# Will this change to a Trainium2 kernel pass its check?

The kernel runs 3 model parts in a row (ast, sdxl, stablelm) on the 8 cores of one Trainium2 chip. It is written with Tile and Bass and kept as a source tree under src/, which a build step joins into one file. The check builds it, runs it in the instruction-level simulator with the race detector on, and compares the outputs with a reference. The source before the change passes.

## The change

~~~diff
--- a/src/ast/plan.py
+++ b/src/ast/plan.py
@@ -9,7 +9,7 @@
 def layer(i):
     a = f"a{i}"
     before, early = (("setup", "setup"), ("a0.sum", "a0.mnorm"))[i]
-    first, attn, mlp = (("setup", "a0.qkv", "a0.qkv"), ("a0.qkv", "a0.up", "a1.qkv"))[i]
+    first, attn, mlp = (("setup", "a0.qkv", "a0.qkv"), ("a0.qkv", "a1.qkv", "a1.qkv"))[i]
     return [
         Buffer(f"{a}.wqkv", [PART, cfg.COLS, 6 * HEAD], BF16, first, f"{a}.qkv"),
         Buffer(f"{a}.wof", [HEAD, CORES, cfg.WIDTH], BF16, attn, f"{a}.out"),
--- a/src/ast/weights.py
+++ b/src/ast/weights.py
@@ -25,10 +25,11 @@
 class Vectors:
     def __init__(self, env):
         self.env = env
-        self.first, self.rest = Columns(env, "a1st", FIRST_COLUMNS), Columns(env, "a", COLUMNS, env.nc.gpsimd)
+        self.first, self.rest = Columns(env, "a1st", FIRST_COLUMNS), Columns(env, "a", COLUMNS)
     def load_first(self):
         for name in ("g_a", "b_a"):
             self.first.add(name, (self.env.ins[f"ast_{name}"].rearrange("l (k p) -> (l k) p", p=PART), 0))
+        self.first.start(self.env.nc.sync)
         self.first.turn()
     def load(self):
         env, pair = self.env, split(self.env)
@@ -40,6 +41,7 @@
         self.rest.add("b_up", (env.ins["ast_b_up"].rearrange("l (k p) -> (l k) p", p=PART), 0))
         env.nc.gpsimd.dma_start(out=env.tile("a.bo")[:], in_=env.ins["ast_b_o"][:, :][None])
         env.nc.gpsimd.dma_start(out=env.tile("a.bdown")[:], in_=env.ins["ast_b_down"][:, :][None])
+        self.rest.start(env.nc.gpsimd)
         self.rest.turn()
     def col(self, name, index=0, parts=slice(0, PART)):
         return (self.first if name in self.first.at else self.rest).col(name, index, parts)
--- a/src/common/columns.py
+++ b/src/common/columns.py
@@ -6,15 +6,19 @@
         Buffer(f"{tag}.cols", [PART, count], F32, first, last),
     ]
 class Columns:
-    def __init__(self, env, tag, count, queue=None):
-        self.env, self.tag, self.count, self.at, self.used = env, tag, count, {}, 0
-        self.queue = queue or env.nc.sync
+    def __init__(self, env, tag, count):
+        self.env, self.tag, self.count, self.at, self.used, self.loads = env, tag, count, {}, 0, []
     def add(self, name, *pieces):
         self.at[name] = self.used
         rows = pieces[0][0].shape[0]
         for view, start in pieces:
-            self.queue.dma_start(out=self.env.tile(f"{self.tag}.rows")[self.used : self.used + rows, start : start + view.shape[1]], in_=view)
+            place = self.env.tile(f"{self.tag}.rows")[self.used : self.used + rows, start : start + view.shape[1]]
+            self.loads.append((place, view))
         self.used += rows
+        assert self.used <= self.count
+    def start(self, queue):
+        for place, view in self.loads:
+            queue.dma_start(out=place, in_=view)
     def turn(self):
         env, nc = self.env, self.env.nc
         assert self.used == self.count, (self.tag, self.used)
--- a/src/schedule.py
+++ b/src/schedule.py
@@ -1,7 +1,7 @@
 STAGES = (
     ["setup", "a0.norm", "a.vectors", "a0.qkv", "a0.attn", "s.vectors", "l.vectors", "a0.out", "a0.mnorm", "a0.up", "a0.down", "s.columns", "a0.sum"]
-    + ["a1.norm", "s.memory", "a1.qkv", "a1.attn", "a1.out", "a1.mnorm", "a1.up", "a1.down", "l.tables", "s.heads", "a1.sum"]
-    + ["s.norm", "s.qkv", "s.attn", "s.out", "a.publish", "s.cross", "s.cout", "s.mnorm", "s.up", "s.down", "s.sum"]
+    + ["a1.norm", "s.memory", "a1.qkv", "a1.attn", "a1.out", "a1.mnorm", "a1.up", "a1.down", "l.tables", "a1.sum"]
+    + ["s.norm", "s.heads", "s.qkv", "s.attn", "s.out", "a.publish", "s.cross", "s.cout", "s.mnorm", "s.up", "s.down", "s.sum"]
     + ["l.norm", "s.publish", "l.qkv", "l.attn", "l.out", "l.end"]
 )
 FIRST, LAST = STAGES[0], STAGES[-1]
--- a/src/sdxl/weights.py
+++ b/src/sdxl/weights.py
@@ -32,6 +32,6 @@
         env = self.env
         for name in ("g_a", "b_a", "g_c", "b_c", "g_m", "b_m", "b_gate", "b_up"):
             self.add(name, (env.ins[f"sdxl_{name}"].rearrange("(k p) -> k p", p=PART), 0))
-        for name in ("bo", "bco", "bdown"):
-            env.nc.sync.dma_start(out=env.tile(f"s.{name}")[:], in_=env.ins[f"sdxl_b_{name[1:]}"][None, :])
+        rows = [(env.tile(f"s.{name}")[:], env.ins[f"sdxl_b_{name[1:]}"][None, :]) for name in ("bo", "bco", "bdown")]
+        env.stream.load("s_vectors", self.loads + rows, env.stream.signals)
 
--- a/src/stablelm/causal.py
+++ b/src/stablelm/causal.py
@@ -15,7 +15,7 @@
         self.s.matmul(out, lhs, rhs, True, False, needs)
         return self.s.matmul(out[:, at : at + size], self.ident[:size, :size], self.mask[:size, kind, :size], False, True, mark=True)
     def score(self, i, b):
-        s, (at, size), bank = self.s, ROWS[b], b % 2
+        s, (at, size), bank = self.s, ROWS[b], b % 2 if i < 2 else 0
         out = self.banks.flat(bank)[:size, : at + size]
         q, k = self.env.tile("q")[:, i, at : at + size], self.env.tile("k")[:, i, : at + size]
         made = self.masked(out, q, k, at, 0, (self.ready["q", i], self.ready["k", i], *self.banks.needs(bank)))
@@ -26,7 +26,7 @@
         column = i % 2 * len(ROWS) + b
         return self.env.tile(f"neg{i // 2}")[:, column : column + 1]
     def turn(self, i):
-        s, bank = self.s, 6 + i % 2
+        s, bank = self.s, 1
         row, needs = self.banks.flat(bank)[:1, :N], (self.least[i], *self.banks.needs(bank))
         for b, (at, size) in enumerate(ROWS):
             turned = s.matmul(row[:, at : at + size], self.least_of(i, b)[:size], self.ident[:size, :size], needs=needs, mark=b == len(ROWS) - 1)
@@ -66,14 +66,17 @@
     def run(self):
         n = len(self.outs)
         self.turn(0)
+        self.turn(1)
         for i in range(n):
             self.weigh(i)
-            if i:
-                self.divide(i - 1)
-            if i + 2 < n:
-                self.scores(i + 2)
+            if i == 0:
+                continue
+            if i + 1 < n:
+                self.scores(i + 1)
+            self.sum(i - 1)
             if i + 1 < n:
                 self.turn(i + 1)
-            self.sum(i)
+            self.divide(i - 1)
+        self.sum(n - 1)
         self.divide(n - 1)
 
--- a/src/stablelm/layer.py
+++ b/src/stablelm/layer.py
@@ -5,7 +5,7 @@
     return attention.follow(env, cols, (env.tile("s.x")[:], env.tile("y1")[:, : env.tile("s.x").shape[1]]))
 def stages(env, cols):
     return {
-        "l.vectors": lambda: (rotary.load(env), cols.load()),
+        "l.vectors": lambda: cols.load(),
         "l.tables": lambda: rotary.tables(env, cols),
         "l.norm": lambda: (attention.gather(env), attention.share(env)),
         "l.qkv": lambda: attention.attend(env, cols),
--- a/src/stablelm/rotary.py
+++ b/src/stablelm/rotary.py
@@ -14,19 +14,21 @@
             table[j, PART + low] = table[j, PART + high] = 1.0
         table[head + cfg.TURNED : head + HEAD, 2 * PART] = 1.0
     return table
-def load(env):
-    nc = env.nc
-    nc.sync.dma_start(out=env.tile("l.raw")[:], in_=nc.inline_tensor(constants(), name="rotary_table")[:, :])
+def sources(env):
+    table = env.nc.inline_tensor
     upper = np.triu(np.full((PART, PART), NEVER, np.float32), 1)
-    masks = nc.inline_tensor(np.stack([upper, upper.T], 1), name="causal_table")
-    nc.sync.dma_start(out=env.tile("l.masks")[:], in_=masks[:, :, :])
     odd = np.zeros((SHARD, WINDOW + PART), np.float32)
     for i in range(cfg.SENT):
         odd[2 * i + 1, EARLIEST + i] = 1.0
-    nc.sync.dma_start(out=env.tile("l.odd.raw")[:], in_=nc.inline_tensor(odd, name="odd_table")[:, :])
+    loads = [
+        (env.tile("l.raw")[:], table(constants(), name="rotary_table")[:, :]),
+        (env.tile("l.masks")[:], table(np.stack([upper, upper.T], 1), name="causal_table")[:, :, :]),
+        (env.tile("l.odd.raw")[:], table(odd, name="odd_table")[:, :]),
+    ]
     for i, name in enumerate(("cos", "sin")):
         for b, (at, size) in enumerate(blocks(cfg.TOKENS, PART)):
-            nc.sync.dma_start(out=env.tile("l.angles")[:size, i, b, :], in_=env.ins[f"stablelm_{name}"][at : at + size, :])
+            loads.append((env.tile("l.angles")[:size, i, b, :], env.ins[f"stablelm_{name}"][at : at + size, :]))
+    return loads
 def tables(env, cols):
     cols.turn()
     nc, angles, turned, raw = env.nc, env.tile("l.angles"), env.tile("l.turned"), env.tile("l.raw")
--- a/src/stablelm/weights.py
+++ b/src/stablelm/weights.py
@@ -1,6 +1,6 @@
 from src.common.columns import Columns
 from src.common.shapes import HEAD, PART
-from src.stablelm import config as cfg
+from src.stablelm import config as cfg, rotary
 from src.stablelm.plan import COLUMNS
 BY_BLOCK = "(k p) c -> p k c"
 def qkv(env):
@@ -15,5 +15,6 @@
         env = self.env
         for name in ("g_a", "b_a", "b_k", "b_q", "b_v"):
             self.add(name, (env.ins[f"stablelm_{name}"].rearrange("(k p) -> k p", p=PART), 0))
+        env.stream.load("l_vectors", self.loads + rotary.sources(env), env.stream.signals)
 assert cfg.MINE == 4 * HEAD
 
~~~

## Review

The change touches plan.py buffer lifetimes, Columns loading, the stage order, a stream load with signals, and StableLM causal banks. The first question is which files src/ holds, so that the setters of memory, semaphores and queues can be located.

~~~text
$ wc -l src/*
     1 src/NAME
    58 src/ast/attention.py
    22 src/ast/config.py
    25 src/ast/layer.py
    33 src/ast/mlp.py
    40 src/ast/plan.py
    46 src/ast/weights.py
   206 src/build.py
    52 src/common/arena.py
    19 src/common/banks.py
    26 src/common/columns.py
    24 src/common/consts.py
    14 src/common/env.py
    44 src/common/exchange.py
    53 src/common/follow.py
    30 src/common/gathered.py
    42 src/common/heads.py
    20 src/common/matmul.py
    42 src/common/mlp.py
    46 src/common/norm.py
    28 src/common/products.py
     4 src/common/project.py
     9 src/common/publish.py
    34 src/common/qkv.py
    22 src/common/rows.py
    70 src/common/section.py
    18 src/common/shapes.py
    54 src/common/shares.py
    32 src/common/softmax.py
    18 src/common/stream.py
   100 src/common/units.py
    47 src/main.py
    16 src/schedule.py
    54 src/sdxl/attention.py
    22 src/sdxl/config.py
    79 src/sdxl/cross.py
    33 src/sdxl/layer.py
    29 src/sdxl/memory.py
    33 src/sdxl/mlp.py
    58 src/sdxl/plan.py
    36 src/sdxl/weights.py
    56 src/stablelm/attention.py
    78 src/stablelm/causal.py
    16 src/stablelm/config.py
    15 src/stablelm/layer.py
    40 src/stablelm/plan.py
    62 src/stablelm/project.py
    46 src/stablelm/rotary.py
    18 src/stablelm/weights.py
  1970 total
~~~

The listing showed 48 Python files, with stream.py of 18 lines and section.py of 70 lines in src/common. The next question is how Stream loads tensors, and which semaphores its load call uses and waits on.

~~~text
$ cat -n src/common/stream.py | sed -n '1,18p'
1	RING = 8
2	class Stream:
3	    def __init__(self, env):
4	        self.env, self.turn, self.signals = env, 0, 0
5	        self.ring = [env.tc.alloc_semaphore(f"stream{i}") for i in range(RING)]
6	        self.go = env.tc.alloc_semaphore("stream_go")
7	    def signal(self):
8	        self.env.nc.tensor.sem_inc(self.go, 1)
9	        self.signals += 1
10	    def load(self, name, loads, behind):
11	        queue, arrived = self.env.nc.sync, self.ring[self.turn % RING]
12	        self.turn += 1
13	        tiles = {view.tensor.name: self.env.arena.by_tensor[view.tensor.name] for view, _ in loads}
14	        with self.env.tc.tile_critical(name="load_" + name, done={(arrived, 16 * len(loads)): [t[:] for t in tiles.values()]}):
15	            if behind:
16	                queue.wait_ge(self.go, behind)
17	            for view, source in loads:
18	                queue.dma_start(out=view, in_=source).then_inc(arrived, 16)
~~~

The file sizes put causal.py at 78 lines. The question is which banks score, turn, sum and divide use before the change, and which events each of them waits on.

~~~text
$ cat -n src/stablelm/causal.py | sed -n '1,78p'
1	from src.common.shapes import ACT, ALU, AXIS, HEAD, PART
2	from src.stablelm import config as cfg
3	from src.stablelm.plan import ROWS
4	N = cfg.TOKENS
5	LATE = 256
6	class Heads:
7	    def __init__(self, s, banks, ready, outs):
8	        self.s, self.env, self.banks, self.ready, self.outs = s, s.env, banks, ready, outs
9	        self.mask, self.ident = s.env.tile("l.mask"), s.env.tile("ident")
10	        self.least, self.row, self.weighed, self.summed, self.mixed = {}, {}, {}, {}, {}
11	    def work(self, name, i):
12	        return self.env.tile(f"{name}{i % 2}")
13	    def masked(self, out, lhs, rhs, at, kind, needs):
14	        size = out.shape[0]
15	        self.s.matmul(out, lhs, rhs, True, False, needs)
16	        return self.s.matmul(out[:, at : at + size], self.ident[:size, :size], self.mask[:size, kind, :size], False, True, mark=True)
17	    def score(self, i, b):
18	        s, (at, size), bank = self.s, ROWS[b], b % 2
19	        out = self.banks.flat(bank)[:size, : at + size]
20	        q, k = self.env.tile("q")[:, i, at : at + size], self.env.tile("k")[:, i, : at + size]
21	        made = self.masked(out, q, k, at, 0, (self.ready["q", i], self.ready["k", i], *self.banks.needs(bank)))
22	        neg = self.least_of(i, b)[:size]
23	        self.least[i] = s.do("dve", self.env.nc.vector.tensor_reduce, out=neg, in_=out, axis=AXIS.X, op=ALU.max, negate=True, needs=(made,))
24	        self.banks.release(bank, 1, self.least[i])
25	    def least_of(self, i, b):
26	        column = i % 2 * len(ROWS) + b
27	        return self.env.tile(f"neg{i // 2}")[:, column : column + 1]
28	    def turn(self, i):
29	        s, bank = self.s, 6 + i % 2
30	        row, needs = self.banks.flat(bank)[:1, :N], (self.least[i], *self.banks.needs(bank))
31	        for b, (at, size) in enumerate(ROWS):
32	            turned = s.matmul(row[:, at : at + size], self.least_of(i, b)[:size], self.ident[:size, :size], needs=needs, mark=b == len(ROWS) - 1)
33	        self.row[i] = s.do("dve", self.env.nc.vector.tensor_copy, self.env.tile("q")[HEAD : HEAD + 1, i, :N], row, needs=(turned,))
34	        self.banks.release(bank, 1, self.row[i])
35	    def place(self, i, b):
36	        first = 2 + i % 2 * 2
37	        return (first, 0) if b == 0 else (first + 1, (b - 1) * LATE)
38	    def weigh(self, i):
39	        s, weights, outs, made = self.s, self.work("weights", i), [], []
40	        for b, (at, size) in enumerate(ROWS):
41	            bank, column = self.place(i, b)
42	            outs.append(self.banks.flat(bank)[:size, column : column + N - at])
43	            needs = (self.row[i], *(self.banks.needs(bank) if column == 0 else ()))
44	            made.append(self.masked(outs[b], self.env.tile("k")[:, i, at : at + size], self.env.tile("q")[:, i, at:N], 0, 1, needs))
45	        for b, (at, size) in enumerate(ROWS):
46	            needs = (made[0] if b == 0 else made[-1], self.summed.get(i - 2))
47	            token = s.do("act", self.env.nc.scalar.activation, weights[:size, b, at:N], outs[b], ACT.Exp, needs=needs)
48	            self.weighed[i, b] = token
49	        for b in range(len(ROWS)):
50	            self.banks.release(self.place(i, b)[0], 1, token)
51	    def sum(self, i):
52	        s, weights, bank = self.s, self.work("weights", i), 6 + i % 2
53	        for b, (at, size) in enumerate(ROWS):
54	            needs = (self.weighed[i, b], self.ready["v", i // 2], *(self.banks.needs(bank) if b == 0 else ()))
55	            last = b == len(ROWS) - 1
56	            self.summed[i] = s.matmul(self.banks.flat(bank)[:, at:N], self.env.tile("v")[:size, b, i, :], weights[:size, b, at:N], b == 0, last, needs, last)
57	    def divide(self, i):
58	        s, nc, rinv, sums = self.s, self.env.nc, self.work("rinv", i)[:, :N], self.banks.flat(6 + i % 2)
59	        log = s.do("act", nc.scalar.activation, rinv, sums[HEAD:, :N], ACT.Ln, needs=(self.summed[i], self.mixed.get(i - 2)))
60	        inverse = s.do("act", nc.scalar.activation, rinv, rinv, ACT.Exp, scale=-1.0, needs=(log,))
61	        self.mixed[i] = s.do("dve", nc.vector.tensor_tensor, out=self.outs[i], in0=sums[:HEAD, :N], in1=rinv, op=ALU.mult, needs=(inverse,))
62	        self.banks.release(6 + i % 2, 1, self.mixed[i], inverse)
63	    def scores(self, i):
64	        for b in range(len(ROWS)):
65	            self.score(i, b)
66	    def run(self):
67	        n = len(self.outs)
68	        self.turn(0)
69	        for i in range(n):
70	            self.weigh(i)
71	            if i:
72	                self.divide(i - 1)
73	            if i + 2 < n:
74	                self.scores(i + 2)
75	            if i + 1 < n:
76	                self.turn(i + 1)
77	            self.sum(i)
78	        self.divide(n - 1)
~~~

The file sizes put the banks helper into 19 lines of banks.py. The question is how many PSUM banks it hands out and what its needs call returns for a bank that was used earlier.

~~~text
$ cat -n src/common/banks.py | sed -n '1,19p'
1	from src.common.shapes import F32, PART
2	TILES = ((0, 2), (2, 2), (4, 2), (6, 2))
3	COLUMNS = 512
4	class Banks:
5	    def __init__(self, env):
6	        self.tiles = [(first, count, env.arena.banks(first, [PART, count, COLUMNS], F32)) for first, count in TILES]
7	        self.free = [()] * 8
8	    def view(self, bank, count=1):
9	        for first, n, tile in self.tiles:
10	            if first <= bank and bank + count <= first + n:
11	                return tile[:, bank - first : bank - first + count, :]
12	        raise AssertionError((bank, count))
13	    def flat(self, bank):
14	        return self.view(bank)[:, 0, :]
15	    def needs(self, bank, count=1):
16	        return [token for i in range(bank, bank + count) for token in self.free[i]]
17	    def release(self, bank, count, *tokens):
18	        for i in range(bank, bank + count):
19	            self.free[i] = tokens
~~~

The file sizes put the section helper into 70 lines of section.py, and the causal code in the change calls a matmul with needs and mark. The question is how marks and waits are counted between engines in a section.

~~~text
$ cat -n src/common/section.py | sed -n '1,70p'
1	ENGINES = ("pe", "act", "dve", "pool")
2	class Token:
3	    def __init__(self, engine, value):
4	        self.engine, self.value = engine, value
5	class Semaphores:
6	    def __init__(self, env, sets=2):
7	        self.sets = [{e: env.tc.alloc_semaphore(f"section{i}_{e}") for e in ENGINES} for i in range(sets)]
8	        self.turn = 0
9	    def take(self):
10	        self.turn += 1
11	        return self.sets[self.turn % len(self.sets)]
12	class Section:
13	    def __init__(self, env, name):
14	        self.env, self.name, self.sems = env, name, env.semaphores.take()
15	        nc = env.nc
16	        self.queues = {"pe": nc.tensor, "act": nc.scalar, "dve": nc.vector, "pool": nc.gpsimd}
17	        self.count, self.seen, self.tiles = dict.fromkeys(ENGINES, 0), {}, {}
18	        self.last = {e: {} for e in ENGINES}
19	        self.open = {e: set() for e in ENGINES}
20	    def __enter__(self):
21	        self.done = {}
22	        self.body = self.env.tc.tile_critical(name=self.name, done=self.done)
23	        self.body.__enter__()
24	        return self
25	    def __exit__(self, *error):
26	        assert error[0] or not any(self.open.values()), f"{self.name}: the last matmul does not count"
27	        for engine in ENGINES:
28	            for name, value in self.last[engine].items():
29	                self.done.setdefault((self.sems[engine], value), []).append(self.tiles[name][:])
30	            if self.count[engine]:
31	                self.done.setdefault((self.sems[engine], self.count[engine]), [])
32	        return self.body.__exit__(*error)
33	    def need(self, engine, *tokens):
34	        for token in tokens:
35	            if token is not None and self.seen.get((engine, token.engine), 0) < token.value:
36	                self.queues[engine].wait_ge(self.sems[token.engine], token.value)
37	                self.seen[engine, token.engine] = token.value
38	    def touch(self, engine, aps):
39	        for ap in aps:
40	            name = getattr(getattr(ap, "tensor", None), "name", None)
41	            if name in self.env.arena.by_tensor:
42	                self.tiles[name] = self.env.arena.by_tensor[name]
43	                self.open[engine].add(name)
44	    def mark(self, engine, instruction):
45	        instruction.then_inc(self.sems[engine], 1)
46	        self.count[engine] += 1
47	        for name in self.open[engine]:
48	            self.last[engine][name] = self.count[engine]
49	        self.open[engine].clear()
50	        return Token(engine, self.count[engine])
51	    def do(self, engine, call, *args, needs=(), **kwargs):
52	        if engine == "pool" and self.count[engine]:
53	            needs = (*needs, Token(engine, self.count[engine]))
54	        self.need(engine, *needs)
55	        self.touch(engine, (*args, *kwargs.values()))
56	        return self.mark(engine, call(*args, **kwargs))
57	    def matmul(self, out, lhs, rhs, start=True, stop=True, needs=(), mark=False):
58	        self.need("pe", *needs)
59	        self.touch("pe", (out, lhs, rhs))
60	        instruction = self.env.nc.tensor.matmul(out, lhsT=lhs, rhs=rhs, start=start, stop=stop)
61	        return self.mark("pe", instruction) if mark else None
62	    def accumulate(self, out, pairs, needs=(), start=True, stop=True, mark=True):
63	        last, token = len(pairs) - 1, None
64	        for i, (lhs, rhs) in enumerate(pairs):
65	            token = self.matmul(out, lhs, rhs, start and i == 0, stop and i == last, needs if i == 0 else (), mark and i == last)
66	        return token
67	    def warm(self, out, count, needs=()):
68	        zeros = self.env.tile("zeros")
69	        for i in range(count):
70	            self.matmul(out, zeros[:, : out.shape[0]], zeros[:, : out.shape[1]], needs=needs, mark=i == count - 1)
~~~

The files showed a ring of 8 semaphores with waits on stream_go in stream.py, and per-bank tokens in banks.py that a later release replaces. The question is where src/ calls signal, stream.load, the go semaphore, and the Columns methods.

~~~text
$ grep -rnE 'signal\(|stream\.|Columns|\.add\(|\.turn\(|sem_clear|wait_ge|alloc_semaphore|def loads|\bqueue\b|tile_critical' src
src/sdxl/layer.py:3:def loads(env):
src/sdxl/layer.py:15:        "s.columns": lambda: cols.turn(),
src/sdxl/layer.py:27:        "s.sum": lambda: mlp.add(env, next_norm()),
src/sdxl/mlp.py:33:    Shares(env, "s", WAVES).add(env.tile("s.x")[:], env.tile("s.bdown")[:], follow, warm=(cfg.WARM_SUM, cfg.WARM_NORM))
src/sdxl/attention.py:26:        products.run(s, banks, source.group, [job(0, 4), job(1, 6), job(2, 2)], source.rounds(), begun=env.stream.signal)
src/sdxl/weights.py:1:from src.common.columns import Columns
src/sdxl/weights.py:28:class Vectors(Columns):
src/sdxl/weights.py:34:            self.add(name, (env.ins[f"sdxl_{name}"].rearrange("(k p) -> k p", p=PART), 0))
src/schedule.py:11:        before = env.stream.signals
src/schedule.py:16:                    env.stream.load(name.replace(".", "_"), make(), env.stream.signals if env.stream.signals > before else 0)
src/common/section.py:7:        self.sets = [{e: env.tc.alloc_semaphore(f"section{i}_{e}") for e in ENGINES} for i in range(sets)]
src/common/section.py:22:        self.body = self.env.tc.tile_critical(name=self.name, done=self.done)
src/common/section.py:36:                self.queues[engine].wait_ge(self.sems[token.engine], token.value)
src/common/section.py:43:                self.open[engine].add(name)
src/common/publish.py:5:        lambda queue: (
src/common/publish.py:6:            queue.dma_start(out=out[:SHARD, :], in_=mine),
src/common/publish.py:7:            queue.dma_start(out=out[SHARD:, :].rearrange("(r p) c -> p r c", p=SHARD), in_=others),
src/common/units.py:77:        self.turn(0)
src/common/units.py:88:                self.turn(i + 1)
src/common/stream.py:5:        self.ring = [env.tc.alloc_semaphore(f"stream{i}") for i in range(RING)]
src/common/stream.py:6:        self.go = env.tc.alloc_semaphore("stream_go")
src/common/stream.py:7:    def signal(self):
src/common/stream.py:11:        queue, arrived = self.env.nc.sync, self.ring[self.turn % RING]
src/common/stream.py:14:        with self.env.tc.tile_critical(name="load_" + name, done={(arrived, 16 * len(loads)): [t[:] for t in tiles.values()]}):
src/common/stream.py:16:                queue.wait_ge(self.go, behind)
src/common/stream.py:18:                queue.dma_start(out=view, in_=source).then_inc(arrived, 16)
src/common/mlp.py:27:        products.run(s, banks, source.group, jobs[first : first + len(PAIRS)], rounds, begun=None if first else s.env.stream.signal)
src/common/rows.py:19:                env.stream.signal()
src/common/columns.py:8:class Columns:
src/common/columns.py:9:    def __init__(self, env, tag, count, queue=None):
src/common/columns.py:11:        self.queue = queue or env.nc.sync
src/common/columns.py:16:            self.queue.dma_start(out=self.env.tile(f"{self.tag}.rows")[self.used : self.used + rows, start : start + view.shape[1]], in_=view)
src/common/follow.py:25:            places, tokens = self.norm.turn(self.normed, ks, banks, applied[i])
src/ast/layer.py:3:def loads(env):
src/ast/layer.py:12:        "a0.sum": lambda: mlp.add(env, 0, attention.follow(env, 1, cols)),
src/ast/layer.py:13:        "a1.sum": lambda: mlp.add(env, 1, next_norm()),
src/ast/mlp.py:33:    Shares(env, f"a{i}", WAVES).add(env.tile("a.x")[:], env.tile("a.bdown")[:, i, :], follow, warm=(cfg.WARM_SUM, cfg.WARM_NORM))
src/ast/attention.py:34:        products.run(s, banks, source.group, jobs, source.rounds(), begun=env.stream.signal)
src/ast/weights.py:3:from src.common.columns import Columns
src/ast/weights.py:28:        self.first, self.rest = Columns(env, "a1st", FIRST_COLUMNS), Columns(env, "a", COLUMNS, env.nc.gpsimd)
(63 lines in all)
~~~

It answered that the go signals come from products.run, rows.py line 19 and mlp.py line 27, the ring only from stream.py; the list was cut at 40 of 63. Open hazards: ring reuse by two extra loads, banks 0, 1, 6 and 7, queue order. The ring reuse hazard depends on how Tile treats a done semaphore that is named again in a later critical section. The question is which pages of docs describe tile_critical, done, and the reuse or clearing of its semaphores.

~~~text
$ grep -rnE 'done=|tile_critical.*(semaphore|clear|reset|order)|alloc_semaphore' docs
(library or docs, not printed)
~~~

The grep pointed to 02-tile.md lines 118 to 173 for critical sections, and to line 324 on waits that can be scheduled before the increment. What does the page say about shared done semaphores and the order of entry of sections?

~~~text
$ cat -n docs/trainium-docs/programming-models/02-tile.md | sed -n '133,178p'
(library or docs, not printed)
~~~

It answered that counts of listed semaphores accumulate until the context closes, and that an increment of such a semaphore, unless it comes from another core, waits until the count of the previous section is complete. The banks hazard needs the users of all eight banks around the StableLM heads. The question is how attention.py calls Heads.

~~~text
$ cat -n src/stablelm/attention.py | sed -n '1,56p'
1	from src.common.banks import Banks
2	from src.common.follow import FollowRounded
3	from src.common.gathered import Gathered
4	from src.common.section import Section
5	from src.common.shapes import CORES, HEAD, PART, SHARD
6	from src.stablelm import config as cfg
7	from src.stablelm.causal import Heads
8	from src.stablelm.plan import EARLIEST, MEETINGS, ROWS
9	from src.stablelm.project import BLOCKS, Projection
10	def follow(env, cols, before):
11	    columns, (x, y) = Gathered(env, "l", cfg.COLS, cfg.GATHER_WAVES), before
12	    gain, bias = (lambda k: cols.col("g_a", k)), (lambda k: cols.col("b_a", k))
13	    return FollowRounded(env, x, y, env.tile("l.n")[:], "work1", cfg.EPS, columns.mine, columns.size, gain, bias, slice(1, SHARD, 2))
14	def gather(env):
15	    Gathered(env, "l", cfg.COLS, cfg.GATHER_WAVES).send()
16	def share(env):
17	    y, width = env.tile("y1"), env.tile("s.x").shape[1]
18	    env.nc.vector.tensor_copy(y[:, width:], y[:, : cfg.WIDTH - width])
19	    env.exchange.swap([[(env.tile("l.back")[:], y[:].rearrange("p (s c) -> p s c", s=CORES))]], settle=True)
20	def attend(env, cols):
21	    mixed = [env.tile(f"l.m{j}") for j in range(BLOCKS)]
22	    outs = [mixed[i // 2][i % 2 * HEAD : (i % 2 + 1) * HEAD, :] for i in range(cfg.HEADS)]
23	    with Section(env, "l_attention") as s:
24	        banks = Banks(env)
25	        s.warm(banks.flat(0), cfg.WARM)
26	        work = Projection(s, banks, cols, Gathered(env, "l", cfg.COLS, cfg.GATHER_WAVES))
27	        heads = Heads(s, banks, work.ready, outs)
28	        work.run([lambda i=i: heads.scores(i) for i in (0, 1)])
29	        heads.run()
30	def send(env):
31	    env.exchange.gather([(env.tile(f"l.mall{j}")[:], env.tile(f"l.m{j}")[:]) for j in range(BLOCKS)])
32	def out(env):
33	    weight, back, odd = env.tile("l.wo"), env.tile("l.back"), env.tile("l.odd")
34	    with Section(env, "l_out") as s:
35	        banks = Banks(env)
36	        out = [banks.flat(b)[:size, : cfg.MINE] for b, (_, size) in enumerate(ROWS)]
37	        for b, (_, size) in enumerate(ROWS):
38	            starts = [(r, EARLIEST + start) for block, r, start in MEETINGS if block == b]
39	            s.accumulate(out[b], [(odd[:, start : start + size], back[:, r, :]) for r, start in starts], stop=False, mark=False)
40	        for j in range(BLOCKS):
41	            for b, (at, size) in enumerate(ROWS):
42	                last = j == BLOCKS - 1
43	                pairs = [(env.tile(f"l.mall{j}")[:, r, at : at + size], weight[:, 2 * r + j, :]) for r in range(CORES)]
44	                made = s.accumulate(out[b], pairs, start=False, stop=last, mark=last)
45	                if last:
46	                    y = env.tile(f"l.y{b}")
47	                    s.do("dve", env.nc.vector.tensor_copy, y[:size, :], out[b], needs=(made,))
48	def end(env):
49	    pieces = [(env.tile(f"l.yall{b}")[:size], env.tile(f"l.y{b}")[:size], env.outs[2][at : at + size, :]) for b, (at, size) in enumerate(ROWS)]
50	    env.exchange.to_first([(others, mine) for others, mine, _ in pieces])
51	    def store(queue):
52	        for others, mine, out in pieces:
53	            queue.dma_start(out=out[:, : cfg.MINE], in_=mine)
54	            queue.dma_start(out=out[:, cfg.MINE :].rearrange("p (r c) -> p r c", c=cfg.MINE), in_=others)
55	    env.exchange.on_first(store)
56	assert PART == 2 * HEAD
~~~

The projection file of 62 lines likely holds the code that runs ahead of the heads. The question is which banks project.py hands to q, k and v, and which of their tokens it leaves in the free list.

~~~text
$ cat -n src/stablelm/project.py | sed -n '1,62p'
1	from src.common.heads import SCALE
2	from src.common.shapes import ACT, ALU, HEAD, PART
3	from src.stablelm import config as cfg
4	from src.stablelm.plan import ROWS
5	SPAN = -(-cfg.TOKENS // cfg.SENT)
6	WIDE = SPAN * cfg.SENT
7	BLOCKS = cfg.MINE // PART
8	ORDER = (("k", 0), ("q", 0), ("k", 1), ("q", 1), ("v", 0), ("v", 1))
9	class Projection:
10	    def __init__(self, s, banks, cols, source):
11	        self.s, self.env, self.banks, self.cols, self.source = s, s.env, banks, cols, source
12	        self.ready = {}
13	    def run(self, scores):
14	        *most, final = self.source.rounds()
15	        for part in most:
16	            for bank in range(len(ORDER)):
17	                self.product(bank, part, part is most[0], False)
18	        later = {4: [scores[0]], 5: [scores[1]], 6: []}
19	        for bank, (kind, j) in enumerate(ORDER):
20	            made = self.product(bank, final, False, True)
21	            follow = self.values(j, bank, made) if kind == "v" else self.rotate(kind, j, bank, made)
22	            later.setdefault(bank + 1, []).insert(0, follow)
23	            for call in later.get(bank, ()):
24	                call()
25	        for call in later[len(ORDER)]:
26	            call()
27	    def product(self, bank, part, begin, end):
28	        kind, j = ORDER[bank]
29	        at, weight = "kqv".index(kind) * cfg.MINE + j * PART, self.env.tile("l.wqkv")
30	        pairs = [(weight[:, k, at : at + PART], self.source.tokens(k, slice(0, SPAN))) for k in part]
31	        return self.s.accumulate(self.banks.flat(bank)[:, :WIDE], pairs, (), begin, end, end)
32	    def rotate(self, kind, j, bank, made):
33	        s, env, nc, n = self.s, self.env, self.env.nc, cfg.TOKENS
34	        flat, straight, crossed = (env.tile(f"l.{name}{bank}") for name in ("flat", "straight", "crossed"))
35	        bias, scale = (self.cols.col("b_k", j), 1.0) if kind == "k" else (env.tile("l.qbias")[:, j : j + 1], SCALE)
36	        out = s.do("act", nc.scalar.activation, flat[:], self.banks.flat(bank)[:, :n], ACT.Identity, bias=bias, scale=scale, needs=(made,))
37	        self.banks.release(bank, 1, out)
38	        along = s.do("dve", nc.vector.tensor_tensor, out=straight[:], in0=flat[:], in1=env.tile("l.cos")[:], op=ALU.mult, needs=(out,))
39	        def follow():
40	            other = 6 + bank % 2
41	            swapped = s.matmul(self.banks.flat(other)[:, :n], env.tile("l.rotate")[:], flat[:], needs=(out, *self.banks.needs(other)), mark=True)
42	            cross = s.do("dve", nc.vector.tensor_tensor, out=crossed[:], in0=self.banks.flat(other)[:, :n], in1=env.tile("l.sin")[:], op=ALU.mult, needs=(swapped,))
43	            self.banks.release(other, 1, cross)
44	            for i in (0, 1):
45	                rows, slot = slice(i * HEAD, (i + 1) * HEAD), 2 * j + i
46	                dst = env.tile(kind)[:HEAD, slot, :n]
47	                self.ready[kind, slot] = s.do("dve", nc.vector.tensor_tensor, out=dst, in0=straight[rows, :], in1=crossed[rows, :], op=ALU.add, needs=(along, cross))
48	        return follow
49	    def values(self, j, bank, made):
50	        s, env, nc, n = self.s, self.env, self.env.nc, cfg.TOKENS
51	        vt, out = env.tile(f"vt{j}")[:, :n], self.banks.flat(bank)[:, : len(ROWS) * PART].rearrange("p (b c) -> p b c", c=PART)
52	        flat = s.do("act", nc.scalar.activation, vt, self.banks.flat(bank)[:, :n], ACT.Identity, bias=self.cols.col("b_v", j), needs=(made,))
53	        def follow():
54	            for b, (at, size) in enumerate(ROWS):
55	                turned = s.matmul(out[:size, b, :], vt[:, at : at + size], env.tile("ident")[:], needs=(flat,), mark=b == len(ROWS) - 1)
56	            whole = cfg.TOKENS // PART
57	            for size, part in ((PART, slice(0, whole)), (cfg.TOKENS % PART, slice(whole, whole + 1))):
58	                dst = env.tile("v")[:size, part, 2 * j : 2 * j + 2, :HEAD]
59	                token = s.do("act", nc.scalar.copy, dst, out[:size, part, :].rearrange("p b (n e) -> p b n e", e=HEAD), needs=(turned,))
60	            self.ready["v", j] = token
61	            self.banks.release(bank, 1, token)
62	        return follow
~~~

Those lines showed that bank 0 and bank 1 tokens come from rotate and least, and that scores(0), scores(1) and values are emitted ahead of heads.run, so each bank token exists. The go counter is raised in rows.py line 19 and in the products code that mlp.py line 27 names. The question is at which point of an engine's stream the signal is made and whether it lies in a section body.

~~~text
$ cat -n src/common/rows.py | sed -n '1,22p'
1	from src.common.banks import Banks
2	from src.common.section import Section
3	from src.common.shapes import ALU, SHARD, even_pieces
4	def project(env, name, x, early, late, bias, follow, warm, go=False):
5	    cuts = even_pieces(x.shape[1], 512)
6	    with Section(env, name) as s:
7	        banks = Banks(env)
8	        follow.begin(s, banks)
9	        outs = [banks.flat(i)[:SHARD, :size] for i, (_, size) in enumerate(cuts)]
10	        s.warm(banks.flat(0), warm[0])
11	        for out, (at, size) in zip(outs, cuts):
12	            s.matmul(out, env.tile("ones")[:1, :SHARD], bias[:, at : at + size], stop=False)
13	        for out, (at, size) in zip(outs, cuts):
14	            s.accumulate(out, [(lhs, rows[:, at : at + size]) for lhs, rows in early], start=False, stop=False, mark=False)
15	        for out, (at, size) in zip(outs, cuts):
16	            made = s.accumulate(out, [(lhs, rows[:, at : at + size]) for lhs, rows in late], start=False)
17	            here = x[:, at : at + size]
18	            if go and at == 0:
19	                env.stream.signal()
20	            follow.added(at, size, s.do("dve", env.nc.vector.tensor_tensor, out=here, in0=here, in1=out, op=ALU.add, needs=(made,)))
21	        s.warm(banks.flat(7), warm[1])
22	        follow.end()
~~~

It answered that signal lies in a Section body on the tensor engine, after the first late accumulate in rows.py. The question for the run is whether build, race detector and comparison accept the changed kernel.

## Verdict

1. The change moves s.heads behind s.norm, starts a1.wof and a1.wos at a1.qkv, sends the sdxl and stablelm vector loads through Stream.load, and moves StableLM banks.
2. Bank 1: turn waits for free[1], left by score (causal.py line 24) or the last turn (line 34). Bank 0: each later score waits for the previous release. Banks 6 and 7: sum(2) and sum(3) meet the releases of divide(0) and divide(1). Closed.
3. Order: sum(i-2) is emitted before weigh(i), so summed.get at line 46 finds its token. PE, ACT and DVE waits name earlier instructions. Closed.
4. Stream ring: values count from section entry, and an increment waits for the earlier section's count, on the same sync queue (stream.py line 11); 16 per load covers rows and biases. Closed.
5. stream_go: unlisted, so a load hoisted ahead of work that PE needs could block sync. The signals lie in earlier sections; the scheduler's order was not read. Open, likely harmless.
6. The heaviest risk is step 5; it likely does not fire.

Forecast: passes.

## The check

~~~text
tile_stack_ast_sdxl_stablelm.py: 46 modules, 1819 lines
Relative error of output 0 in the simulator: 3.862e-03
Relative error of output 1 in the simulator: 4.693e-03
Relative error of output 2 in the simulator: 4.715e-03
1 passed
~~~

## What the pass rests on

The run passed with relative errors of at most 4.715e-03. The two row turns that now share bank 1 back to back, where line 29 before used banks 6 and 7, rest on one release. What do turn and run look like in the changed file, line by line?

~~~text
$ cat -n src/stablelm/causal.py | sed -n '17,82p'
17	    def score(self, i, b):
18	        s, (at, size), bank = self.s, ROWS[b], b % 2 if i < 2 else 0
19	        out = self.banks.flat(bank)[:size, : at + size]
20	        q, k = self.env.tile("q")[:, i, at : at + size], self.env.tile("k")[:, i, : at + size]
21	        made = self.masked(out, q, k, at, 0, (self.ready["q", i], self.ready["k", i], *self.banks.needs(bank)))
22	        neg = self.least_of(i, b)[:size]
23	        self.least[i] = s.do("dve", self.env.nc.vector.tensor_reduce, out=neg, in_=out, axis=AXIS.X, op=ALU.max, negate=True, needs=(made,))
24	        self.banks.release(bank, 1, self.least[i])
25	    def least_of(self, i, b):
26	        column = i % 2 * len(ROWS) + b
27	        return self.env.tile(f"neg{i // 2}")[:, column : column + 1]
28	    def turn(self, i):
29	        s, bank = self.s, 1
30	        row, needs = self.banks.flat(bank)[:1, :N], (self.least[i], *self.banks.needs(bank))
31	        for b, (at, size) in enumerate(ROWS):
32	            turned = s.matmul(row[:, at : at + size], self.least_of(i, b)[:size], self.ident[:size, :size], needs=needs, mark=b == len(ROWS) - 1)
33	        self.row[i] = s.do("dve", self.env.nc.vector.tensor_copy, self.env.tile("q")[HEAD : HEAD + 1, i, :N], row, needs=(turned,))
34	        self.banks.release(bank, 1, self.row[i])
35	    def place(self, i, b):
36	        first = 2 + i % 2 * 2
37	        return (first, 0) if b == 0 else (first + 1, (b - 1) * LATE)
38	    def weigh(self, i):
39	        s, weights, outs, made = self.s, self.work("weights", i), [], []
40	        for b, (at, size) in enumerate(ROWS):
41	            bank, column = self.place(i, b)
42	            outs.append(self.banks.flat(bank)[:size, column : column + N - at])
43	            needs = (self.row[i], *(self.banks.needs(bank) if column == 0 else ()))
44	            made.append(self.masked(outs[b], self.env.tile("k")[:, i, at : at + size], self.env.tile("q")[:, i, at:N], 0, 1, needs))
45	        for b, (at, size) in enumerate(ROWS):
46	            needs = (made[0] if b == 0 else made[-1], self.summed.get(i - 2))
47	            token = s.do("act", self.env.nc.scalar.activation, weights[:size, b, at:N], outs[b], ACT.Exp, needs=needs)
48	            self.weighed[i, b] = token
49	        for b in range(len(ROWS)):
50	            self.banks.release(self.place(i, b)[0], 1, token)
51	    def sum(self, i):
52	        s, weights, bank = self.s, self.work("weights", i), 6 + i % 2
53	        for b, (at, size) in enumerate(ROWS):
54	            needs = (self.weighed[i, b], self.ready["v", i // 2], *(self.banks.needs(bank) if b == 0 else ()))
55	            last = b == len(ROWS) - 1
56	            self.summed[i] = s.matmul(self.banks.flat(bank)[:, at:N], self.env.tile("v")[:size, b, i, :], weights[:size, b, at:N], b == 0, last, needs, last)
57	    def divide(self, i):
58	        s, nc, rinv, sums = self.s, self.env.nc, self.work("rinv", i)[:, :N], self.banks.flat(6 + i % 2)
59	        log = s.do("act", nc.scalar.activation, rinv, sums[HEAD:, :N], ACT.Ln, needs=(self.summed[i], self.mixed.get(i - 2)))
60	        inverse = s.do("act", nc.scalar.activation, rinv, rinv, ACT.Exp, scale=-1.0, needs=(log,))
61	        self.mixed[i] = s.do("dve", nc.vector.tensor_tensor, out=self.outs[i], in0=sums[:HEAD, :N], in1=rinv, op=ALU.mult, needs=(inverse,))
62	        self.banks.release(6 + i % 2, 1, self.mixed[i], inverse)
63	    def scores(self, i):
64	        for b in range(len(ROWS)):
65	            self.score(i, b)
66	    def run(self):
67	        n = len(self.outs)
68	        self.turn(0)
69	        self.turn(1)
70	        for i in range(n):
71	            self.weigh(i)
72	            if i == 0:
73	                continue
74	            if i + 1 < n:
75	                self.scores(i + 1)
76	            self.sum(i - 1)
77	            if i + 1 < n:
78	                self.turn(i + 1)
79	            self.divide(i - 1)
80	        self.sum(n - 1)
81	        self.divide(n - 1)
~~~

The lines answered it: line 29 fixes bank 1, lines 68 and 69 emit turn(0) and turn(1) back to back, and line 34 alone hands row[0] to the second. The question is whether the run loses its order between the DVE copy and the next PE write when line 34 goes.

Line 34 of causal.py leaves the DVE token of the copy of row i in free[1], and line 30 makes the next turn wait for it. Without that release, turn(1) at line 69 waits only for least[1] tokens, which score emitted on DVE ahead of the row[0] copy. PE then writes bank 1 while DVE may still read row 0 there, and nothing orders the two. Later turns stand behind weigh on PE, which waits for the earlier row, so turn(1) is the exposed one. The kernel should fail with a data race on bank 1.

~~~diff
--- a/src/stablelm/causal.py
+++ b/src/stablelm/causal.py
@@ -31,7 +31,7 @@
         for b, (at, size) in enumerate(ROWS):
             turned = s.matmul(row[:, at : at + size], self.least_of(i, b)[:size], self.ident[:size, :size], needs=needs, mark=b == len(ROWS) - 1)
         self.row[i] = s.do("dve", self.env.nc.vector.tensor_copy, self.env.tile("q")[HEAD : HEAD + 1, i, :N], row, needs=(turned,))
-        self.banks.release(bank, 1, self.row[i])
+        pass
     def place(self, i, b):
         first = 2 + i % 2 * 2
         return (first, 0) if b == 0 else (first + 1, (b - 1) * LATE)
~~~

The build should succeed, and the simulator's race detector should stop the run with a data race between the PE matmul of turn(1) and the DVE copy of turn(0) in PSUM bank 1.

~~~text
tile_stack_ast_sdxl_stablelm.py: 46 modules, 1819 lines
E   concourse.bass_interp.WorkerRaceCondition: Worker process crashed during simulation: 1 (exit code 1), 2 (exit code 1), 3 (exit code 1), 4 (exit code 1), 5 (exit code 1), 6 (exit code 1), 7 (exit code 1), 8 (exit code 1)
E   Worker 1 raised bass_rust.PsumBankConflict: PSUM bank conflict (core 0): DVE READ(bank0_5033) and the earlier PE WRITE(bank0_5033) both use PSUM bank 1, partitions 0-31, and nothing orders them: the earlier instruction is PE instruction #2080 and engine DVE is only synchronized with PE instructions through #2078. Two engines may not access one 2048-byte PSUM bank within the same 32-partition quadrant at the same time, reads included and whether or not their bytes overlap (here partitions 0-0 on PE and 0-0 on DVE): the bank is one single-ported RAM per partition and the hardware does not arbitrate. On trn2 the NEFF runs to completion and NRT reports TRAINIUM_NC_ERROR_TYPE_PSUM_COLLISION (NRT_EXEC_COMPLETED_WITH_ERR, code 1004), a colliding read can return corrupted data and a colliding Activation or DVE write is mostly dropped; measured for every pairing of a PE write, an Activation read or write and a DVE read or write in one block, clean across quadrants and across banks. Order the two with a semaphore wait, or put them on different banks. (neuron-cc's scheduler fences such pair
E   Prior Instruction I-5262 :  PE Matmult out=[dt.float32@bank0_5033_set+640:[[1024, 1], [1, 128]]] in=[dt.bfloat16@ident_112_set:[[128, 128], [1, 128]], dt.bfloat16@neg0_315_set+4:[[8, 128], [1, 1]]] start_tensor_calc=True stop_tensor_calc=True tile_size=(128, 32) tile_position=(0, 0)  layer=timed_kernel/l.qkv
E   Current Instruction I-5259 : DVE TensorCopy wait:S[section1_pe]>=103 out=[dt.bfloat16@q_187_set+122880:[[1920, 1], [1, 320]]] in=[dt.float32@bank0_5033_set+512:[[1024, 1], [1, 320]]]  update:S[section1_dve]++1 layer=timed_kernel/l.qkv
E   Prior WRITE AP: PhysicalAccessPattern(ap=[[1024, 1], [1, 128]], offset=640, dtype=dt.float32, dynamic_ap_info=None, memref='bank0_5033', memsetref='bank0_5033_set', shape_register=None, bass_ap=None)
E   Current READ AP: PhysicalAccessPattern(ap=[[1024, 1], [1, 320]], offset=512, dtype=dt.float32, dynamic_ap_info=None, memref='bank0_5033', memsetref='bank0_5033_set', shape_register=None, bass_ap=None)
E   Prior Instruction Traceback:
E     File "test_sim_stack_ast_sdxl_stablelm.py", line 1161, in test_tile_stack_ast_sdxl_stablelm
E       _rtest()
E     File "test_sim_stack_ast_sdxl_stablelm.py", line 867, in test_tile_stack_ast_sdxl_stablelm
E       _ret = tile_stack_ast_sdxl_stablelm_kernel(tc, ins, outs)
E     File "src/main.py:47, in tile_stack_ast_sdxl_stablelm_kernel
E       schedule__run(env, work, [*ast_layer__loads(env), *sdxl_layer__loads(env), *stablelm_layer__loads(env)])
E     File "src/schedule.py:13, in schedule__run
E       work[stage]()
E     File "src/stablelm/layer.py:11, in <lambda>
E       "l.qkv": lambda: stablelm_attention__attend(env, cols),
E     File "src/stablelm/attention.py:29, in stablelm_attention__attend
E       heads.run()
E     File "src/stablelm/causal.py:69, in run
E       self.turn(1)
E     File "src/stablelm/causal.py:32, in turn
E       turned = s.matmul(row[:, at : at + size], self.least_of(i, b)[:size], self.ident[:size, :size], needs=needs, mark=b == len(stablelm_plan__ROWS) - 1)
E     File "src/common/section.py:60, in matmul
E       instruction = self.env.nc.tensor.matmul(out, lhsT=lhs, rhs=rhs, start=start, stop=stop)
E   Current Instruction Traceback:
E     File "test_sim_stack_ast_sdxl_stablelm.py", line 1161, in test_tile_stack_ast_sdxl_stablelm
E       _rtest()
E     File "test_sim_stack_ast_sdxl_stablelm.py", line 867, in test_tile_stack_ast_sdxl_stablelm
E       _ret = tile_stack_ast_sdxl_stablelm_kernel(tc, ins, outs)
E     File "src/main.py:47, in tile_stack_ast_sdxl_stablelm_kernel
E       schedule__run(env, work, [*ast_layer__loads(env), *sdxl_layer__loads(env), *stablelm_layer__loads(env)])
E     File "src/schedule.py:13, in schedule__run
E       work[stage]()
E     File "src/stablelm/layer.py:11, in <lambda>
E       "l.qkv": lambda: stablelm_attention__attend(env, cols),
E     File "src/stablelm/attention.py:29, in stablelm_attention__attend
E       heads.run()
E     File "src/stablelm/causal.py:68, in run
E       self.turn(0)
...
E       self.row[i] = s.do("dve", self.env.nc.vector.tensor_copy, self.env.tile("q")[common_shapes__HEAD : common_shapes__HEAD + 1, i, :stablelm_causal__N], row, needs=(turned,))
E     File "src/common/section.py:56, in do
E       return self.mark(engine, call(*args, **kwargs))
E   (The other workers' errors are in this exception's `raised`, and on stderr.)
1 failed
~~~

## Why

In src/stablelm/causal.py the changed turn puts every row in PSUM bank 1, and run emits turn(0) and turn(1) back to back. Line 34 leaves the token of the DVE copy of row 0 in the bank's free list, and line 30 makes the PE matmuls of turn(1) wait for it. With line 34 replaced by pass, the run stopped with a PsumBankConflict on bank 1 between a PE matmul of turn(1) and the DVE copy of turn(0). With line 34 in place the check passed. No run isolates the rest of the change, such as the stream loads or score's bank 0.

In these runs, a turn's write into a PSUM bank held where it waited for the bank's free-list tokens, and failed where the earlier copy's token was missing there and nothing else ordered the two.

Read before the verdict: src/common/stream.py:1-18, src/stablelm/causal.py:1-78, src/common/banks.py:1-19, src/common/section.py:1-70, docs/trainium-docs/programming-models/02-tile.md:133-178, src/stablelm/attention.py:1-56, src/stablelm/project.py:1-62, src/common/rows.py:1-22.
